# Will this change to a Trainium2 kernel pass its check?

The kernel runs 3 model parts in a row (mamba780, stable3, mt5d) on the 8 cores of one Trainium2 chip. It is written with Tile and Bass and kept as a source tree under src/, which a build step joins into one file. The check builds it, runs it in the instruction-level simulator with the race detector on, and compares the outputs with a reference. The source before the change passes.

## The change

~~~diff
--- a/src/common/clock.py
+++ b/src/common/clock.py
@@ -1,10 +1,11 @@
 from src.common.arena import BF16
 COLUMNS = 256
-def warm(g, bank, count):
+def warm(g, bank, count, behind=None):
     k, out = g.consts, g.arena.bank(bank)[:, :COLUMNS]
-    for _ in range(count):
+    if behind is not None:
+        g.nc.tensor.matmul(out, k.ident[:], behind[:, 0, :128].unsqueeze(1).to_broadcast([128, 2, 128]), start=True, stop=True)
+    for _ in range(count - 1):
         g.nc.tensor.matmul(out, k.ident[:], k.ones32[:].bitcast(BF16), start=True, stop=True)
-    if count:
-        g.pe.up(g.nc.tensor.matmul(out, k.ident[:], k.ones32[:].bitcast(BF16), start=True, stop=True))
-        g.finished(k.ident, k.ones32, g.arena.pairs[bank // 2])
+    g.pe.up(g.nc.tensor.matmul(out, k.ident[:], k.ones32[:].bitcast(BF16), start=True, stop=True))
+    g.finished(k.ident, k.ones32, g.arena.pairs[bank // 2], *(() if behind is None else (behind,)))
 
--- a/src/mamba780/norm.py
+++ b/src/mamba780/norm.py
@@ -1,5 +1,6 @@
 from concourse import mybir
 from src.common.arena import BF16
+from src.common.clock import warm
 from src.mamba780 import config as c
 Act, Alu = mybir.ActivationFunctionType, mybir.AluOpType
 def norm(g, p, at):
@@ -16,6 +17,8 @@
             nc.vector.wait_ge(*at.early)
         gain = p.g_a[:, 6 * half:6 * half + 6].unsqueeze(2).to_broadcast([128, 6, 128])
         at.xt = dve.up(nc.vector.tensor_tensor(p.xt[:, 6 * half:6 * half + 6, :], ps[:, :768].rearrange("p (k t) -> p k t", k=6), gain, Alu.mult))
+    nc.tensor.wait_ge(pool.sem, at.ready["after32"])
+    warm(g, 5, 6)
     nc.scalar.wait_ge(*at.x)
     squares = act.up(nc.scalar.activation(p.junk[:], p.x[:], Act.Square, accum_out=p.ssq[:]))
     nc.scalar.wait_ge(pool.sem, at.ready["ident"])
--- a/src/schedule.py
+++ b/src/schedule.py
@@ -24,14 +24,14 @@
     with g.section("mamba in"):
         at.x = g.stream.vectors("m_x", nc.scalar, [(m.x, m.x[:], ins["mamba780_x"][:, :])])
         at.early = g.stream.vectors("m_early", nc.scalar, m_load.early(m, ins))
+        at.rows = g.stream.vectors("rows", nc.scalar, g.vectors.loads)
         at.pid = nc.sync.partition_id()
+        at.late = g.stream.vectors("m_late", nc.sync, m_load.late(m, ins, at.pid))
         at.w_pair = g.stream.vectors("m_pair", nc.sync, m_load.pair(m, ins))
         m_load.gate(g, m, ins, at)
-        at.late = g.stream.vectors("m_late", nc.sync, m_load.late(m, ins, at.pid))
-        at.rows = g.stream.vectors("rows", nc.sync, g.vectors.loads)
         m_load.weights(g, m, ins, at, at.pid)
         s_load.cache(g, s.k, ins["stable3_k_past"], range(1))
-        g.stream.vectors("s_vectors", nc.sync, s_load.vectors(s, ins))
+        s_vectors = g.stream.vectors("s_vectors", nc.sync, s_load.vectors(s, ins))
         s_load.cache(g, s.k, ins["stable3_k_past"], range(1, 12))
         s_load.projections(g, s, ins)
         switch(g, LOG_EXP)
@@ -39,9 +39,11 @@
         at.cleared = links.clear(g, m)
         queries.clear(g, s)
         masks.masks(g, s, at)
+        s_norm.constants(g, s, s_vectors)
         conv.diagonals(g, m, at, range(3, 5), at.early, 7)
         m_norm.norm(g, m, at)
         decay.steps(g, m, at)
+        warm(g, 5, 4)
         switch(g, EXP_TANH)
         conv.diagonals(g, m, at, range(0, 3), at.late, 6)
         at.pair = conv.conv(g, m, at, m.w_pair, at.w_pair, (3, 2), (4, 5))
@@ -51,8 +53,11 @@
         links.links(g, m, at)
         conv.skips(g, m, at)
         at.val = conv.conv(g, m, at, m.w_val, at.w_val, (0, 3), (6, 7))
+        warm(g, 5, 5)
         links.weighted(g, m, at)
+        warm(g, 5, 3)
         mix.mix(g, m, at)
+        warm(g, 5, 3)
         mix.parts(g, m, at)
         switch(g, LOG_EXP)
     x.deal(m.every[:].bitcast(INT32), m.mine[:].bitcast(INT32), "R p S c -> S p R c")
@@ -69,7 +74,9 @@
     with g.section("attention"):
         own = s_load.residual(g, s, m.y0, nc.gpsimd.partition_id())
         s_norm.stats(g, s, at, m.y0)
+        warm(g, 2, 14, m.y0)
         s_norm.norm(g, s, at, m.y0)
+        warm(g, 2, 4)
         project.project(g, s, at)
         v_loads = s_load.cache(g, s.v, ins["stable3_v_past"], range(8))
         nc.sync.wait_ge(*own)
@@ -79,12 +86,12 @@
         t_load.heads(g, ins, at.pid, ("w_q", "w_k", "w_v"), (t.wq, t.wk, t.wv))
         s_load.rest_weights(g, s, ins, at.pid)
         values.clear(g, s, at)
-        project.turn(g, s, at, 0)
+        project.turn(g, s, at)
+        project.product(g, s, at)
         queries.queries(g, s, at)
         scores.scores(g, s, at, 0)
         scored = [at.scored]
-        project.turn(g, s, at, 1)
-        project.product(g, s, at)
+        project.spread(g, s, at)
         softmax.new_scores(g, s, at)
         scores.rows(g, s, at, 0, scored[0])
         scores.scores(g, s, at, 1)
--- a/src/stable3/norm.py
+++ b/src/stable3/norm.py
@@ -2,24 +2,31 @@
 from src.common.arena import BF16
 from src.stable3 import config as c
 Act, Alu, Axis = mybir.ActivationFunctionType, mybir.AluOpType, mybir.AxisListType
+def constants(g, p, ticket):
+    nc, pool = g.nc, g.pool
+    nc.gpsimd.wait_ge(*ticket)
+    pool.up(nc.gpsimd.tensor_scalar(p.turn[:, 1, :c.ROT], p.turn[:, 1, :c.ROT], -1.0, None, Alu.mult))
+    pool.up(nc.gpsimd.tensor_copy(p.gain[:], p.gb[:]))
+    g.finished(p.turn, p.gain, p.gb)
 def stats(g, p, at, y0):
     nc, k, act, dve, pool = g.nc, g.consts, g.act, g.dve, g.pool
     x = y0[:].rearrange("p r c -> p (r c)")
-    at.sin = pool.up(nc.gpsimd.tensor_scalar(p.turn[:, 1, :c.ROT], p.turn[:, 1, :c.ROT], -1.0, None, Alu.mult))
-    at.gain = pool.up(nc.gpsimd.tensor_copy(p.gain[:], p.gb[:]))
     sums = at.arrived = dve.up(nc.vector.tensor_reduce(p.sums[:], x.rearrange("p (i c) -> p i c", i=3), Axis.X, Alu.add))
     nc.vector.wait_ge(dve.sem, sums)
     mean = dve.up(nc.vector.scalar_tensor_tensor(p.sums[:], p.sums[:], 1.0, p.weights[:], Alu.mult, Alu.mult, accum_out=p.mean[:]))
-    nc.scalar.wait_ge(dve.sem, mean)
     for i, span in enumerate((slice(0, c.REPEAT), slice(c.REPEAT, c.INNER))):
-        squares = act.up(nc.scalar.activation(p.h[:, span], x[:, span], Act.Square, bias=p.mean[:], accum_out=p.sq[:, i:i + 1]))
+        squares = act.up(nc.scalar.activation(p.h[:, span], x[:, span], Act.Square, accum_out=p.sq[:, i:i + 1]))
+    nc.vector.wait_ge(dve.sem, mean)
+    square = dve.up(nc.vector.tensor_tensor(p.mean2[:], p.mean[:], p.mean[:], Alu.mult))
     nc.vector.wait_ge(act.sem, squares)
     var = dve.up(nc.vector.scalar_tensor_tensor(p.var[:], p.sq[:, 0:1], 2.0, p.sq[:, 1:2], Alu.mult, Alu.add))
+    nc.vector.wait_ge(dve.sem, var)
+    var = dve.up(nc.vector.scalar_tensor_tensor(p.var[:], p.var[:], 1.0 / c.D, p.mean2[:], Alu.mult, Alu.subtract))
     nc.scalar.wait_ge(dve.sem, var)
-    log = act.up(nc.scalar.activation(p.log[:], p.var[:], Act.Ln, scale=1.0 / c.D, bias=k.eps6[:]))
+    log = act.up(nc.scalar.activation(p.log[:], p.var[:], Act.Ln, bias=k.eps6[:]))
     nc.scalar.wait_ge(act.sem, log)
     at.rstd = act.up(nc.scalar.activation(p.rstd[:], p.log[:], Act.Exp, scale=-0.5))
-    g.finished(y0, p.sums, p.weights, p.mean, p.h, p.sq, p.var, p.log, p.rstd, p.turn, p.gain, p.gb, k.eps6)
+    g.finished(y0, p.sums, p.weights, p.mean, p.h, p.sq, p.var, p.mean2, p.log, p.rstd, k.eps6)
 def norm(g, p, at, y0):
     nc, k, pe, act, dve, pool = g.nc, g.consts, g.pe, g.act, g.dve, g.pool
     x = y0[:].rearrange("p r c -> p (r c)")
@@ -27,8 +34,6 @@
     for out, cols in ((slice(0, c.INNER), slice(0, c.INNER)), (slice(c.INNER, c.D), slice(0, c.REPEAT))):
         at.h = dve.up(nc.vector.tensor_scalar(p.h[:, out], x[:, cols], p.mean[:], p.rstd[:], Alu.add, Alu.mult))
     nc.tensor.wait_ge(dve.sem, at.h)
-    nc.vector.wait_ge(pool.sem, at.gain)
-    nc.scalar.wait_ge(pool.sem, at.gain)
     for bank, tiles in ((0, range(0, 6)), (1, range(6, 14)), (5, range(14, c.KT))):
         ps = g.arena.bank(bank, BF16)
         for i, kt in enumerate(tiles):
--- a/src/stable3/plan.py
+++ b/src/stable3/plan.py
@@ -15,9 +15,9 @@
         take(second, "every", [c.HEAD, 32 * c.B + 32], BF16)
         for name, shape, dtype in (
             ("gb", [128, 2, c.KT], BF16), ("gain", [128, 2, c.KT], F32), ("turn", [c.B, 2, 2 * c.ROT], BF16),
-            ("sums", [128, 3], F32), ("weights", [128, 3], F32), ("mean", [128, 1], F32), ("sq", [128, 2], F32), ("var", [128, 1], F32),
+            ("sums", [128, 3], F32), ("weights", [128, 3], F32), ("mean", [128, 1], F32), ("sq", [128, 2], F32), ("var", [128, 1], F32), ("mean2", [128, 1], F32),
             ("log", [128, 1], F32), ("rstd", [128, 1], F32),
-            ("ht", [128, c.KT, c.B], BF16), ("q", [c.B, c.HEADS, 2 * c.PAD + c.HEAD], BF16), ("k_new", [c.B, c.HEADS, c.HEAD], BF16), ("straight", [c.B, 2, c.HEADS, 2 * c.ROT], F32), ("swap", [c.B, 2, c.HEADS, 2, c.ROT], F32),
+            ("ht", [128, c.KT, c.B], BF16), ("q", [c.B, c.HEADS, 2 * c.PAD + c.HEAD], BF16), ("k_new", [c.B, c.HEADS, c.HEAD], BF16), ("straight", [c.B, 2, c.HEADS, 2 * c.ROT], F32), ("swap", [c.B, 2, c.HEADS, 2, c.ROT], F32), ("k_raw", [c.B, c.HEADS, c.HEAD], F32),
             ("v_new", [c.B, c.OWN], BF16), ("s_new", [c.B, c.HEADS], F32),
             ("new", [128, c.THIRDS], F32), ("top", [128, c.THIRDS], F32), ("shift_by", [128, c.THIRDS], F32), ("total", [128, c.THIRDS], F32),
             ("p_new", [128, c.THIRDS], F32), ("inverse", [128, c.THIRDS], F32),
--- a/src/stable3/project.py
+++ b/src/stable3/project.py
@@ -12,33 +12,39 @@
                                     start=kt == 0, stop=kt == c.KT - 1)
     at.qkv = pe.up(last)
     g.finished(p.ht, *p.w, *g.arena.pairs[1:3])
-def turn(g, p, at, i):
+def turn(g, p, at):
     nc, pe, act, dve = g.nc, g.pe, g.act, g.dve
-    ps = g.arena.bank(2 + i)[:c.B, :c.OWN].rearrange("p (h e) -> p h e", h=c.HEADS)
-    out = p.k_new[:] if i else p.q[:, :, c.PAD:c.PAD + c.HEAD]
+    nc.scalar.wait_ge(pe.sem, at.qkv)
+    at.k_raw = act.up(nc.scalar.copy(p.k_raw[:].rearrange("p h e -> p (h e)"), g.arena.bank(3)[:c.B, :c.OWN]))
+    act.up(nc.scalar.copy(p.v_new[:], g.arena.bank(4)[:c.B, :c.OWN]))
     nc.vector.wait_ge(pe.sem, at.qkv)
-    nc.vector.wait_ge(g.pool.sem, at.sin)
+    at.turned = rotate(g, p, nc.vector, dve, g.arena.bank(2)[:c.B, :c.OWN].rearrange("p (h e) -> p h e", h=c.HEADS), p.q[:, :, c.PAD:c.PAD + c.HEAD], 0)
+    g.finished(p.q, p.k_raw, p.v_new, p.turn, p.straight, p.swap, *g.arena.pairs[1:3])
+def rotate(g, p, engine, count, source, out, i):
     shape = [c.B, c.HEADS, 2 * c.ROT]
-    dve.up(nc.vector.tensor_tensor(p.straight[:, i], ps[:, :, :2 * c.ROT], p.turn[:, 0, :].unsqueeze(1).to_broadcast(shape), Alu.mult))
+    count.up(engine.tensor_tensor(p.straight[:, i], source[:, :, :2 * c.ROT], p.turn[:, 0, :].unsqueeze(1).to_broadcast(shape), Alu.mult))
     for s in range(2):
         sin = p.turn[:, 1, c.ROT * s:c.ROT * (s + 1)].unsqueeze(1).to_broadcast([c.B, c.HEADS, c.ROT])
-        crossed = dve.up(nc.vector.tensor_tensor(p.swap[:, i, :, s, :], ps[:, :, c.ROT * (1 - s):c.ROT * (2 - s)], sin, Alu.mult))
-    plain = dve.up(nc.vector.tensor_copy(out[:, :, 2 * c.ROT:], ps[:, :, 2 * c.ROT:]))
-    nc.vector.wait_ge(dve.sem, crossed)
-    at.turned = dve.up(nc.vector.tensor_tensor(out[:, :, :2 * c.ROT], p.straight[:, i], p.swap[:, i].rearrange("p h s r -> p h (s r)"), Alu.add))
-    g.finished(p.k_new if i else p.q, p.turn, p.straight, p.swap, g.arena.pairs[1])
+        crossed = count.up(engine.tensor_tensor(p.swap[:, i, :, s, :], source[:, :, c.ROT * (1 - s):c.ROT * (2 - s)], sin, Alu.mult))
+    count.up(engine.tensor_copy(out[:, :, 2 * c.ROT:], source[:, :, 2 * c.ROT:]))
+    engine.wait_ge(count.sem, crossed)
+    return count.up(engine.tensor_tensor(out[:, :, :2 * c.ROT], p.straight[:, i], p.swap[:, i].rearrange("p h s r -> p h (s r)"), Alu.add))
 def product(g, p, at):
-    nc, pe, act, dve = g.nc, g.pe, g.act, g.dve
-    nc.scalar.wait_ge(pe.sem, at.qkv)
-    act.up(nc.scalar.copy(p.v_new[:], g.arena.bank(4)[:c.B, :c.OWN]))
-    nc.vector.wait_ge(dve.sem, at.turned)
-    both = dve.up(nc.vector.tensor_tensor(p.product[:], p.q[:, :, c.PAD:c.PAD + c.HEAD], p.k_new[:], Alu.mult))
-    nc.vector.wait_ge(dve.sem, both)
+    nc, act, dve, pool = g.nc, g.act, g.dve, g.pool
+    nc.gpsimd.wait_ge(act.sem, at.k_raw)
+    turned = rotate(g, p, nc.gpsimd, pool, p.k_raw[:], p.k_new[:], 1)
+    nc.gpsimd.wait_ge(pool.sem, turned)
+    nc.gpsimd.wait_ge(dve.sem, at.turned)
+    at.product = pool.up(nc.gpsimd.tensor_tensor(p.product[:], p.q[:, :, c.PAD:c.PAD + c.HEAD], p.k_new[:], Alu.mult))
+    g.finished(p.q, p.k_raw, p.k_new, p.turn, p.straight, p.swap, p.product)
+def spread(g, p, at):
+    nc, dve = g.nc, g.dve
+    nc.vector.wait_ge(g.pool.sem, at.product)
     summed = dve.up(nc.vector.tensor_reduce(p.s_new[:], p.product[:], Axis.X, Alu.add))
     nc.vector.wait_ge(dve.sem, summed)
     shape = [c.B, 2, 16, 2]
     new = p.s_new[:].rearrange("p (a l) -> p a l", a=2).unsqueeze(2).to_broadcast(shape)
     for q in range(2):
         at.s_spread = dve.up(nc.vector.tensor_tensor(p.s_spread[:, q], p.by_seq[:, q].unsqueeze(1).unsqueeze(3).to_broadcast(shape), new, Alu.mult))
-    g.finished(p.v_new, p.q, p.k_new, p.product, p.s_new, p.s_spread, p.by_seq, g.arena.pairs[2])
+    g.finished(p.product, p.s_new, p.s_spread, p.by_seq)
 
--- a/src/stable3/scores.py
+++ b/src/stable3/scores.py
@@ -5,7 +5,7 @@
     for ready in at.qb.values():
         nc.tensor.wait_ge(*ready)
     if n == 1:
-        nc.tensor.wait_ge(dve.sem, at.turned)
+        nc.tensor.wait_ge(g.act.sem, at.k_raw)
     elif n == 2:
         nc.tensor.wait_ge(dve.sem, at.st[0])
     for i in range(c.IN_THIRD):
~~~

## Review

The diff adds warm calls, moves the rows load to the scalar queue and the late load ahead of the pair load on sync, moves the gain copy into s_norm.constants, and drops the mean bias from Square. The first hunk in src/schedule.py reorders loads in the section "mamba in". What surrounds the hunks there: which calls stand before and after each warm(g, 5, ...) and warm(g, 2, ...)?

~~~text
$ cat -n src/schedule.py | sed -n '1,80p'
1	from types import SimpleNamespace
2	from concourse import mybir
3	import concourse.bass as bass
4	from src.common import consts
5	from src.common.clock import warm
6	from src.common.tables import EXP_TANH, LOG_EXP, switch
7	from src.mamba780 import conv, decay, finish, gate, links, mix
8	from src.mamba780 import load as m_load
9	from src.mamba780 import norm as m_norm
10	from src.mt5d import add_out, cross_attention, forward, own_attention, prepare, source
11	from src.mt5d import load as t_load
12	from src.mt5d import norm as t_norm
13	from src.stable3 import config as sc
14	from src.stable3 import keys, masks, out, project, queries, scores, softmax, values
15	from src.stable3 import load as s_load
16	from src.stable3 import norm as s_norm
17	Engine = mybir.EngineType
18	ORDERED = {Engine.PE, Engine.Activation, Engine.DVE, Engine.Pool}
19	INT32 = mybir.dt.int32
20	def by_core(columns):
21	    return columns.rearrange("t (r c) -> t r c", r=8)
22	def mamba(g, m, s, t, at, x, ins, outs, turns):
23	    nc = g.nc
24	    with g.section("mamba in"):
25	        at.x = g.stream.vectors("m_x", nc.scalar, [(m.x, m.x[:], ins["mamba780_x"][:, :])])
26	        at.early = g.stream.vectors("m_early", nc.scalar, m_load.early(m, ins))
27	        at.pid = nc.sync.partition_id()
28	        at.w_pair = g.stream.vectors("m_pair", nc.sync, m_load.pair(m, ins))
29	        m_load.gate(g, m, ins, at)
30	        at.late = g.stream.vectors("m_late", nc.sync, m_load.late(m, ins, at.pid))
31	        at.rows = g.stream.vectors("rows", nc.sync, g.vectors.loads)
32	        m_load.weights(g, m, ins, at, at.pid)
33	        s_load.cache(g, s.k, ins["stable3_k_past"], range(1))
34	        g.stream.vectors("s_vectors", nc.sync, s_load.vectors(s, ins))
35	        s_load.cache(g, s.k, ins["stable3_k_past"], range(1, 12))
36	        s_load.projections(g, s, ins)
37	        switch(g, LOG_EXP)
38	        at.ready = consts.build(g)
39	        at.cleared = links.clear(g, m)
40	        queries.clear(g, s)
41	        masks.masks(g, s, at)
42	        conv.diagonals(g, m, at, range(3, 5), at.early, 7)
43	        m_norm.norm(g, m, at)
44	        decay.steps(g, m, at)
45	        switch(g, EXP_TANH)
46	        conv.diagonals(g, m, at, range(0, 3), at.late, 6)
47	        at.pair = conv.conv(g, m, at, m.w_pair, at.w_pair, (3, 2), (4, 5))
48	        decay.fade(g, m, at)
49	        at.vectors = g.vectors.turn(g, at.rows, 7)
50	        gate.gate(g, m, at)
51	        links.links(g, m, at)
52	        conv.skips(g, m, at)
53	        at.val = conv.conv(g, m, at, m.w_val, at.w_val, (0, 3), (6, 7))
54	        links.weighted(g, m, at)
55	        mix.mix(g, m, at)
56	        mix.parts(g, m, at)
57	        switch(g, LOG_EXP)
58	    x.deal(m.every[:].bitcast(INT32), m.mine[:].bitcast(INT32), "R p S c -> S p R c")
59	    with g.section("turn a"):
60	        turns.turn("ADADADADADADADAD")
61	    with g.section("mamba out"):
62	        finish.finish(g, m, at)
63	    x.gather(m.y0[:], m.y[:], "R p c -> S p R c")
64	    nc.gpsimd.dma_start(out=by_core(outs[0][:, :]), in_=m.y0[:])
65	    with g.section("turn b"):
66	        turns.turn("ADADADADADADAD")
67	def stable(g, m, s, t, at, x, ins, outs, turns):
68	    nc = g.nc
69	    with g.section("attention"):
70	        own = s_load.residual(g, s, m.y0, nc.gpsimd.partition_id())
71	        s_norm.stats(g, s, at, m.y0)
72	        s_norm.norm(g, s, at, m.y0)
73	        project.project(g, s, at)
74	        v_loads = s_load.cache(g, s.v, ins["stable3_v_past"], range(8))
75	        nc.sync.wait_ge(*own)
76	        nc.sync.wait_ge(g.pe.sem, at.h_read)
77	        v_loads += s_load.cache(g, s.v, ins["stable3_v_past"], range(8, 12))
78	        s_load.head_weights(g, s, ins, at.pid)
79	        t_load.heads(g, ins, at.pid, ("w_q", "w_k", "w_v"), (t.wq, t.wk, t.wv))
80	        s_load.rest_weights(g, s, ins, at.pid)
~~~

The first new warm follows m_norm.norm's ident work; the others sit after decay.steps, conv.conv, links.weighted and mix.mix, and in the attention section. Hazard A: warm reads k.ident and k.ones32 behind a wait on at.ready["after32"], a name in the diff, set by consts.build at line 38 of src/schedule.py. Which count does after32 hold, and which writes come before it?

~~~text
$ cat -n src/common/consts.py | sed -n '1,60p'
1	from concourse import mybir
2	from src.common.arena import BF16, F32
3	Alu = mybir.AluOpType
4	class Consts:
5	    def __init__(self, region):
6	        self.tensors = []
7	        def take(name, shape, dtype):
8	            return region.take(name, shape, dtype, self.tensors)
9	        self.ident = take("ident", [128, 128], BF16)
10	        self.ident32 = take("ident32", [128, 128], F32)
11	        self.ones32 = take("ones32", [128, 128], F32)
12	        self.upto32 = take("upto32", [128, 128], F32)
13	        self.after32 = take("after32", [128, 128], F32)
14	        self.eps5 = take("eps5", [128, 1], F32)
15	        self.eps6 = take("eps6", [128, 1], F32)
16	        self.ones = take("ones", [128, 1], BF16)
17	def build(program):
18	    nc, k, pool, ready = program.nc, program.consts, program.pool, {}
19	    for tensor, value in ((k.eps5, 1e-5), (k.eps6, 1e-6), (k.ones, 1.0)):
20	        pool.up(nc.gpsimd.memset(tensor[:], value))
21	    for name, sign, compare in (("ident", 1, Alu.is_equal), ("ident32", 1, Alu.is_equal), ("ones32", 0, None),
22	                                ("upto32", 1, Alu.is_ge), ("after32", -1, Alu.is_gt)):
23	        out = getattr(k, name)[:]
24	        filled = ready[name] = pool.up(nc.gpsimd.memset(out, 1.0))
25	        if compare:
26	            nc.gpsimd.wait_ge(pool.sem, filled)
27	            ready[name] = pool.up(nc.gpsimd.affine_select(out, out, [[sign, 128]], compare, 0.0, base=0, channel_multiplier=-sign))
28	    program.finished(*k.tensors)
29	    return ready
~~~

after32 is the last table filled in src/common/consts.py lines 21 to 27, so its count stands after the increments of ident and ones32 on the same pool semaphore; hazard A has its producer. Hazard B: the new warm(g, 5, 6) writes bank 5 inside norm, a hunk of src/mamba780/norm.py. Which banks does norm use before and after it, and who waits for them?

~~~text
$ cat -n src/mamba780/norm.py | sed -n '1,55p'
1	from concourse import mybir
2	from src.common.arena import BF16
3	from src.mamba780 import config as c
4	Act, Alu = mybir.ActivationFunctionType, mybir.AluOpType
5	def norm(g, p, at):
6	    nc, k, pe, act, dve, pool = g.nc, g.consts, g.pe, g.act, g.dve, g.pool
7	    nc.tensor.wait_ge(pool.sem, at.ready["ident"])
8	    nc.tensor.wait_ge(*at.x)
9	    for half in range(2):
10	        ps = g.arena.bank(half, BF16)
11	        for i in range(6):
12	            turned = nc.tensor.transpose(ps[:, 128 * i:128 * i + 128], p.x[:, 6 * half + i::c.KT], k.ident[:])
13	        done = pe.up(turned)
14	        nc.vector.wait_ge(pe.sem, done)
15	        if half == 0:
16	            nc.vector.wait_ge(*at.early)
17	        gain = p.g_a[:, 6 * half:6 * half + 6].unsqueeze(2).to_broadcast([128, 6, 128])
18	        at.xt = dve.up(nc.vector.tensor_tensor(p.xt[:, 6 * half:6 * half + 6, :], ps[:, :768].rearrange("p (k t) -> p k t", k=6), gain, Alu.mult))
19	    nc.scalar.wait_ge(*at.x)
20	    squares = act.up(nc.scalar.activation(p.junk[:], p.x[:], Act.Square, accum_out=p.ssq[:]))
21	    nc.scalar.wait_ge(pool.sem, at.ready["ident"])
22	    nc.scalar.wait_ge(act.sem, squares)
23	    log = act.up(nc.scalar.activation(p.log[:], p.ssq[:], Act.Ln, scale=1.0 / c.D, bias=k.eps5[:]))
24	    nc.scalar.wait_ge(act.sem, log)
25	    at.rstd = act.up(nc.scalar.activation(p.rstd[:], p.log[:], Act.Exp, scale=-0.5))
26	    nc.vector.wait_ge(pool.sem, at.ready["after32"])
27	    nc.vector.wait_ge(act.sem, at.rstd)
28	    diag = dve.up(nc.vector.tensor_scalar(p.rdiag[:], k.ident32[:], p.rstd[:], None, Alu.mult))
29	    nc.tensor.wait_ge(dve.sem, diag)
30	    ps = g.arena.bank(2)[:, :128]
31	    done = pe.up(nc.tensor.matmul(ps, k.ones32[:], p.rdiag[:], start=True, stop=True))
32	    nc.vector.wait_ge(pe.sem, done)
33	    at.rb = dve.up(nc.vector.tensor_copy(p.rb[:], ps))
34	    g.finished(p.x, p.xt, p.g_a, p.junk, p.ssq, p.log, p.rstd, p.rdiag, p.rb, k.ident, k.ident32, k.ones32, k.eps5, *g.arena.pairs[:2])
~~~

norm in src/mamba780/norm.py writes banks 0, 1 and 2 (lines 10 and 30), not 5, so the first warm meets no bank of norm. Following hazard B through the warms after decay, conv, weighted and mix, and the attention warm in bank 2: which lines in src/ take a bank or end a pair, and which of them lie in the files called around those warms?

~~~text
$ grep -rnE 'arena\.(bank|pairs)|banks?\b.*=|warm\(' src
src/stable3/norm.py:33:        ps = g.arena.bank(bank, BF16)
src/stable3/norm.py:37:        (nc.scalar if bank == 1 else nc.vector).wait_ge(pe.sem, at.h_read)
src/stable3/norm.py:40:            if bank == 1:
src/stable3/norm.py:44:    g.finished(y0, p.mean, p.h, p.rstd, p.gain, p.ht, k.ident, g.arena.pairs[0], g.arena.pairs[2])
src/stable3/queries.py:13:        bank = (0, 1, 5)[i % 3]
src/stable3/queries.py:14:        ps = g.arena.bank(bank, BF16)[:, :2 * c.HEADS * c.B]
src/stable3/queries.py:24:        free[bank] = at.qb[letter] = count.sem, count.up(copy(p.qb[:, 2 * i:2 * i + 2].rearrange("p i h b -> p (i h b)"), ps))
src/stable3/queries.py:25:    g.finished(p.q, p.qb, k.ident, g.arena.pairs[0], g.arena.pairs[2])
src/stable3/values.py:17:    ps = g.arena.bank(6)[:c.B, :c.HEADS]
src/stable3/values.py:22:    g.finished(p.p_spread, p.by_pair, p.p_new, p.by_head, p.new_diag, k.ident32, g.arena.pairs[3])
src/stable3/values.py:25:    mix = g.arena.bank(5)[:, :c.HEADS * c.B].rearrange("p (h b) -> p b h", h=c.HEADS)
src/stable3/values.py:38:    g.finished(p.pb, *p.v[2 * n:2 * n + 2], g.arena.pairs[2])
src/stable3/values.py:41:    mix = g.arena.bank(5)[:c.HEAD, :c.HEADS * c.B].rearrange("p (h b) -> p h b", h=c.HEADS)
src/stable3/values.py:48:    g.finished(p.v_new, p.new_diag, p.mix, g.arena.pairs[2])
src/stable3/project.py:11:            last = nc.tensor.matmul(g.arena.bank(2 + i)[:c.B, :c.OWN], p.ht[:, kt, :], tile[:, i, kt % c.GROUP, :],
src/stable3/project.py:14:    g.finished(p.ht, *p.w, *g.arena.pairs[1:3])
src/stable3/project.py:17:    ps = g.arena.bank(2 + i)[:c.B, :c.OWN].rearrange("p (h e) -> p h e", h=c.HEADS)
src/stable3/project.py:29:    g.finished(p.k_new if i else p.q, p.turn, p.straight, p.swap, g.arena.pairs[1])
src/stable3/project.py:33:    act.up(nc.scalar.copy(p.v_new[:], g.arena.bank(4)[:c.B, :c.OWN]))
src/stable3/project.py:43:    g.finished(p.v_new, p.q, p.k_new, p.product, p.s_new, p.s_spread, p.by_seq, g.arena.pairs[2])
src/stable3/scores.py:4:    banks = g.arena.pairs[n % 2]
src/stable3/scores.py:23:    banks = g.arena.pairs[n % 2]
src/stable3/scores.py:27:        src = banks[quad, :].rearrange("p (i s a l q) -> p q a s i l", s=c.LOW, a=2, l=2, q=2)[:, quarter // 2, quarter % 2]
src/stable3/softmax.py:7:    ps = g.arena.bank(6)[:, :c.THIRDS]
src/stable3/softmax.py:12:    g.finished(p.s_spread, p.third, p.new, p.by_side, p.mask, g.arena.pairs[3])
src/stable3/out.py:5:    ps = g.arena.bank(bank)[:, :cols.stop - cols.start]
src/stable3/out.py:9:    g.finished(p.every, weights, g.arena.pairs[bank // 2])
src/stable3/out.py:13:    g.dve.up(g.nc.vector.tensor_tensor(y[:, cols], g.arena.bank(bank)[:c.B, :cols.stop - cols.start], x[:, cols], Alu.add))
src/stable3/out.py:14:    g.finished(y, x, g.arena.pairs[bank // 2])
src/stable3/keys.py:7:    def turn(self, engines, warm_bank=None):
src/stable3/keys.py:17:            ps = g.arena.bank(6 + side, BF16)
src/stable3/keys.py:24:                warm(g, warm_bank, 2)
src/stable3/keys.py:29:        g.finished(g.consts.ident, g.arena.pairs[3], *self.p.k[start:-(-self.count // c.TURNS)])
src/mamba780/mix.py:7:    ps = g.arena.bank(4)[:, :c.OWN].rearrange("p (m t) -> p m t", m=c.TILES)
src/mamba780/mix.py:21:    g.finished(p.skip_diag, p.ut, p.vd, p.link, p.mg, p.m, p.m2, p.sg, p.sgo, g.arena.pairs[2])
src/mamba780/mix.py:27:        ps = g.arena.bank(bank)[:, :2 * c.OUT]
src/mamba780/mix.py:34:    ps = g.arena.bank(5)[:, :1]
src/mamba780/mix.py:41:    g.finished(p.w_o, p.mg, p.m2, p.mine, k.ones, *g.arena.pairs[:3])
src/mamba780/norm.py:10:        ps = g.arena.bank(half, BF16)
src/mamba780/norm.py:30:    ps = g.arena.bank(2)[:, :128]
(107 lines in all)
~~~

queries, project, scores and mix share banks with the warms: queries.py line 13 takes 0, 1 and 5, scores.py line 4 takes pair 0 or 1, and mix.py line 34 takes bank 5; the listing stopped at 40 of 107 lines, so it is incomplete. Hazard B in mix.py: does bank 4 or 5 there hold a live result when warm(g, 5, 3) runs before and after mix.mix?

~~~text
$ cat -n src/mamba780/mix.py | sed -n '1,45p'
1	from concourse import mybir
2	from src.common.arena import F32
3	from src.mamba780 import config as c
4	Act, Alu = mybir.ActivationFunctionType, mybir.AluOpType
5	def mix(g, p, at):
6	    nc, pe, act, dve = g.nc, g.pe, g.act, g.dve
7	    ps = g.arena.bank(4)[:, :c.OWN].rearrange("p (m t) -> p m t", m=c.TILES)
8	    nc.tensor.wait_ge(dve.sem, at.skip)
9	    nc.tensor.wait_ge(dve.sem, at.vd)
10	    for m in range(c.TILES):
11	        nc.tensor.matmul(ps[:, m, :], p.skip_diag[:, m, :], p.ut[:, m, :], start=True, stop=False)
12	        for e in range(2):
13	            last = nc.tensor.matmul(ps[:, m, :], p.vd[:, 2 * m + e, :], p.link[:, 2 * m + e, :], start=False, stop=e == 1)
14	    done = pe.up(last)
15	    nc.vector.wait_ge(pe.sem, done)
16	    nc.vector.wait_ge(dve.sem, at.sg)
17	    at.mg = dve.up(nc.vector.tensor_tensor(p.mg[:], ps, p.sgo[:], Alu.mult))
18	    m = dve.up(nc.vector.tensor_tensor(p.m[:], ps, p.sg[:], Alu.mult))
19	    nc.scalar.wait_ge(dve.sem, m)
20	    at.m2 = act.up(nc.scalar.activation(p.m2[:], p.m[:], Act.Square))
21	    g.finished(p.skip_diag, p.ut, p.vd, p.link, p.mg, p.m, p.m2, p.sg, p.sgo, g.arena.pairs[2])
22	def parts(g, p, at):
23	    nc, k, pe, act, dve = g.nc, g.consts, g.pe, g.act, g.dve
24	    nc.tensor.wait_ge(*at.w_o)
25	    nc.tensor.wait_ge(dve.sem, at.mg)
26	    for i, bank in enumerate((0, 1, 2, 3)):
27	        ps = g.arena.bank(bank)[:, :2 * c.OUT]
28	        for m in range(c.TILES):
29	            last = nc.tensor.matmul(ps, p.mg[:, m, :], p.w_o[:, m, 2 * c.OUT * i:2 * c.OUT * (i + 1)], start=m == 0, stop=m == c.TILES - 1)
30	        done = pe.up(last)
31	        out, count, copy = p.mine[:, 2 * i:2 * i + 2, :c.OUT], *((act, nc.scalar.copy) if i % 2 else (dve, nc.vector.tensor_copy))
32	        (nc.scalar if i % 2 else nc.vector).wait_ge(pe.sem, done)
33	        count.up(copy(out, ps.rearrange("p (s c) -> p s c", s=2)))
34	    ps = g.arena.bank(5)[:, :1]
35	    nc.tensor.wait_ge(act.sem, at.m2)
36	    for m in range(c.TILES):
37	        last = nc.tensor.matmul(ps, p.m2[:, m, :], k.ones[:], start=m == 0, stop=m == c.TILES - 1)
38	    done = pe.up(last)
39	    nc.vector.wait_ge(pe.sem, done)
40	    dve.up(nc.vector.tensor_copy(p.mine[:, :, c.OUT:].bitcast(F32), ps.unsqueeze(1).to_broadcast([128, 8, 1])))
41	    g.finished(p.w_o, p.mg, p.m2, p.mine, k.ones, *g.arena.pairs[:3])
~~~

The diff removes the vector and scalar engines' waits for the gain in src/stable3/norm.py and gives warm bank 2 in the attention section. Hazard C: which waits now stand before the reads of p.gain, and does Square in stats still sit behind a wait for the vector engine's work?

~~~text
$ cat -n src/stable3/norm.py | sed -n '1,45p'
1	from concourse import mybir
2	from src.common.arena import BF16
3	from src.stable3 import config as c
4	Act, Alu, Axis = mybir.ActivationFunctionType, mybir.AluOpType, mybir.AxisListType
5	def stats(g, p, at, y0):
6	    nc, k, act, dve, pool = g.nc, g.consts, g.act, g.dve, g.pool
7	    x = y0[:].rearrange("p r c -> p (r c)")
8	    at.sin = pool.up(nc.gpsimd.tensor_scalar(p.turn[:, 1, :c.ROT], p.turn[:, 1, :c.ROT], -1.0, None, Alu.mult))
9	    at.gain = pool.up(nc.gpsimd.tensor_copy(p.gain[:], p.gb[:]))
10	    sums = at.arrived = dve.up(nc.vector.tensor_reduce(p.sums[:], x.rearrange("p (i c) -> p i c", i=3), Axis.X, Alu.add))
11	    nc.vector.wait_ge(dve.sem, sums)
12	    mean = dve.up(nc.vector.scalar_tensor_tensor(p.sums[:], p.sums[:], 1.0, p.weights[:], Alu.mult, Alu.mult, accum_out=p.mean[:]))
13	    nc.scalar.wait_ge(dve.sem, mean)
14	    for i, span in enumerate((slice(0, c.REPEAT), slice(c.REPEAT, c.INNER))):
15	        squares = act.up(nc.scalar.activation(p.h[:, span], x[:, span], Act.Square, bias=p.mean[:], accum_out=p.sq[:, i:i + 1]))
16	    nc.vector.wait_ge(act.sem, squares)
17	    var = dve.up(nc.vector.scalar_tensor_tensor(p.var[:], p.sq[:, 0:1], 2.0, p.sq[:, 1:2], Alu.mult, Alu.add))
18	    nc.scalar.wait_ge(dve.sem, var)
19	    log = act.up(nc.scalar.activation(p.log[:], p.var[:], Act.Ln, scale=1.0 / c.D, bias=k.eps6[:]))
20	    nc.scalar.wait_ge(act.sem, log)
21	    at.rstd = act.up(nc.scalar.activation(p.rstd[:], p.log[:], Act.Exp, scale=-0.5))
22	    g.finished(y0, p.sums, p.weights, p.mean, p.h, p.sq, p.var, p.log, p.rstd, p.turn, p.gain, p.gb, k.eps6)
23	def norm(g, p, at, y0):
24	    nc, k, pe, act, dve, pool = g.nc, g.consts, g.pe, g.act, g.dve, g.pool
25	    x = y0[:].rearrange("p r c -> p (r c)")
26	    nc.vector.wait_ge(act.sem, at.rstd)
27	    for out, cols in ((slice(0, c.INNER), slice(0, c.INNER)), (slice(c.INNER, c.D), slice(0, c.REPEAT))):
28	        at.h = dve.up(nc.vector.tensor_scalar(p.h[:, out], x[:, cols], p.mean[:], p.rstd[:], Alu.add, Alu.mult))
29	    nc.tensor.wait_ge(dve.sem, at.h)
30	    nc.vector.wait_ge(pool.sem, at.gain)
31	    nc.scalar.wait_ge(pool.sem, at.gain)
32	    for bank, tiles in ((0, range(0, 6)), (1, range(6, 14)), (5, range(14, c.KT))):
33	        ps = g.arena.bank(bank, BF16)
34	        for i, kt in enumerate(tiles):
35	            turned = nc.tensor.transpose(ps[:, 128 * i:128 * i + 128], p.h[:, kt::c.KT], k.ident[:])
36	        at.h_read = pe.up(turned)
37	        (nc.scalar if bank == 1 else nc.vector).wait_ge(pe.sem, at.h_read)
38	        for i, kt in enumerate(tiles):
39	            src, gain, bias = ps[:, 128 * i + 32:128 * i + 128], p.gain[:, 0, kt:kt + 1], p.gain[:, 1, kt:kt + 1]
40	            if bank == 1:
41	                at.ht_act = act.up(nc.scalar.activation(p.ht[:, kt, :], src, Act.Identity, scale=gain, bias=bias))
42	            else:
43	                at.ht_dve = dve.up(nc.vector.tensor_scalar(p.ht[:, kt, :], src, gain, bias, Alu.mult, Alu.add))
44	    g.finished(y0, p.mean, p.h, p.rstd, p.gain, p.ht, k.ident, g.arena.pairs[0], g.arena.pairs[2])
~~~

mix writes bank 4 at lines 11 to 13 and parts writes bank 5 at line 37, after the last warm of this section, and reads it at line 40, so those lines leave no bank 5 result live across warm. norm.py line 13 was what ordered Square after the vector engine; the diff drops it. Hazard D: p.k_raw and p.mean2 are new, and p.gain and p.turn are written earlier. Where does src/stable3/plan.py place them and beside which tiles?

~~~text
$ cat -n src/stable3/plan.py | sed -n '1,60p'
1	from src.common.arena import BF16, F32
2	from src.stable3 import config as c
3	class Plan:
4	    def __init__(self, r):
5	        def take(region, name, shape, dtype):
6	            tensor = region.take("s_" + name, shape, dtype)
7	            setattr(self, name, tensor)
8	        keys, values, first, second, third = (x.again() for x in (r.keys, r.values, r.first, r.second, r.third))
9	        self.k = [keys.take(f"s_k{i}", [128, c.IN_TILE * c.ROW], BF16) for i in range(c.PAIRS // c.IN_TILE)]
10	        self.v = [values.take(f"s_v{i}", [128, c.IN_TILE * c.ROW], BF16) for i in range(c.PAIRS // c.IN_TILE)]
11	        self.w = [third.take(f"s_w{i}", [128, 3, c.GROUP, c.OWN], BF16) for i in range(c.KT // c.GROUP)]
12	        take(first, "wo_head", [c.HEAD, 32, c.HEAD_OUT], BF16)
13	        take(first, "wo_rest", [c.HEAD, 32, c.REST_OUT], BF16)
14	        take(r.values.again(49920), "h", [128, c.D], BF16)
15	        take(second, "every", [c.HEAD, 32 * c.B + 32], BF16)
16	        for name, shape, dtype in (
17	            ("gb", [128, 2, c.KT], BF16), ("gain", [128, 2, c.KT], F32), ("turn", [c.B, 2, 2 * c.ROT], BF16),
18	            ("sums", [128, 3], F32), ("weights", [128, 3], F32), ("mean", [128, 1], F32), ("sq", [128, 2], F32), ("var", [128, 1], F32),
19	            ("log", [128, 1], F32), ("rstd", [128, 1], F32),
20	            ("ht", [128, c.KT, c.B], BF16), ("q", [c.B, c.HEADS, 2 * c.PAD + c.HEAD], BF16), ("k_new", [c.B, c.HEADS, c.HEAD], BF16), ("straight", [c.B, 2, c.HEADS, 2 * c.ROT], F32), ("swap", [c.B, 2, c.HEADS, 2, c.ROT], F32),
21	            ("v_new", [c.B, c.OWN], BF16), ("s_new", [c.B, c.HEADS], F32),
22	            ("new", [128, c.THIRDS], F32), ("top", [128, c.THIRDS], F32), ("shift_by", [128, c.THIRDS], F32), ("total", [128, c.THIRDS], F32),
23	            ("p_new", [128, c.THIRDS], F32), ("inverse", [128, c.THIRDS], F32),
24	            ("by_seq", [c.B, 2, 16], F32),
25	            ("third", [c.B, c.THIRDS], F32),
26	            ("by_pair", [128, 16, 2], F32),
27	            ("by_head", [128, 2, 2], F32),
28	            ("by_side", [128, 2], F32),
29	            ("x_head", [c.B, c.HEAD_OUT], BF16), ("x_rest", [c.B, c.REST_OUT], BF16),
30	        ):
31	            take(r.rest, name, shape, dtype)
32	        work = r.third.again()
33	        for name, shape, dtype in (
34	            ("product", [c.B, c.HEADS, c.HEAD], F32), ("s_spread", [c.B, 2, 2, 16, 2], F32), ("qb", [128, 12, c.HEADS, c.B], BF16),
35	            ("mask", [128, c.LOW, 2, 16], F32), ("st", [128, c.THIRDS, c.SPAN], F32), ("e", [128, c.THIRDS, c.SPAN], BF16), ("p", [128, c.THIRDS, c.SPAN], BF16),
36	            ("pb", [128, c.THIRDS, c.LOW, c.IN_THIRD, 2 * c.HEADS], BF16), ("p_spread", [128, c.THIRDS, 32], F32),
37	            ("new_diag", [c.B, c.HEADS, c.B], BF16), ("mix", [c.HEAD, c.HEADS, c.B], BF16),
38	            ("y_head", [c.B, c.HEAD_OUT], BF16), ("y_rest", [c.B, c.REST_OUT], BF16),
39	        ):
40	            take(work, name, shape, dtype)
41	        self.spare = work
42	        self.gaps = [second, first, r.rest]
~~~

plan.py line 31 puts gain, turn, gb and the small tiles in r.rest, and lines 32 to 34 put product first in r.third, where line 11 also puts the weights w. That leaves the size of r.rest open for k_raw and mean2. Hazards D and E: where are the regions sized and the gaps taken up, and where are gather, vectors and finished defined, and at.arrived, at.sin and at.gain waited on?

~~~text
$ grep -rnE 'Region\(|\.again\(|class |def (vectors|gather|finished|take|section|loads|again|residual)|\.gaps|\.spare|at\.(arrived|gain|sin)\b|rest *=|rest=' src
src/main.py:28:        t = DecoderPlan(arena, s.spare, s.gaps)
src/stable3/norm.py:8:    at.sin = pool.up(nc.gpsimd.tensor_scalar(p.turn[:, 1, :c.ROT], p.turn[:, 1, :c.ROT], -1.0, None, Alu.mult))
src/stable3/norm.py:9:    at.gain = pool.up(nc.gpsimd.tensor_copy(p.gain[:], p.gb[:]))
src/stable3/norm.py:10:    sums = at.arrived = dve.up(nc.vector.tensor_reduce(p.sums[:], x.rearrange("p (i c) -> p i c", i=3), Axis.X, Alu.add))
src/stable3/norm.py:30:    nc.vector.wait_ge(pool.sem, at.gain)
src/stable3/norm.py:31:    nc.scalar.wait_ge(pool.sem, at.gain)
src/stable3/project.py:20:    nc.vector.wait_ge(g.pool.sem, at.sin)
src/stable3/plan.py:3:class Plan:
src/stable3/plan.py:5:        def take(region, name, shape, dtype):
src/stable3/plan.py:8:        keys, values, first, second, third = (x.again() for x in (r.keys, r.values, r.first, r.second, r.third))
src/stable3/plan.py:14:        take(r.values.again(49920), "h", [128, c.D], BF16)
src/stable3/plan.py:32:        work = r.third.again()
src/stable3/plan.py:41:        self.spare = work
src/stable3/plan.py:42:        self.gaps = [second, first, r.rest]
src/stable3/load.py:3:def vectors(p, ins):
src/stable3/load.py:30:def residual(g, p, y0, pid):
src/stable3/keys.py:4:class Keys:
src/mamba780/plan.py:3:class Plan:
src/mamba780/plan.py:6:        work = r.values.again()
src/mamba780/plan.py:7:        def take(region, name, shape, dtype):
src/mamba780/plan.py:10:        first, second = r.first.again(), r.second.again()
src/mamba780/plan.py:33:        inbox = r.values.again(55040)
src/mamba780/finish.py:8:    sq = at.arrived = dve.up(nc.vector.tensor_reduce(p.sq[:], p.every[:, :, c.OUT:].bitcast(F32).rearrange("p r c -> p (r c)"), Axis.X, Alu.add))
src/common/section.py:1:class Count:
src/common/section.py:8:class Program:
src/common/section.py:13:    def section(self, name):
src/common/section.py:15:    def finished(self, *tensors):
src/common/section.py:19:class Section:
src/common/arena.py:5:class Region:
src/common/arena.py:8:    def again(self, skip=0):
src/common/arena.py:9:        return Region(self.arena, self.start + skip, self.end)
src/common/arena.py:10:    def take(self, name, shape, dtype, owner=None):
src/common/arena.py:21:class Arena:
src/common/arena.py:27:            setattr(self, name, Region(self, start, end))
src/common/stream.py:2:class Stream:
src/common/stream.py:23:    def vectors(self, name, engine, loads, *sources):
src/common/consts.py:4:class Consts:
src/common/consts.py:7:        def take(name, shape, dtype):
src/common/vectors.py:3:class Vectors:
src/common/exchange.py:2:class Exchange:
(47 lines in all)
~~~

src/common/exchange.py, stream.py, arena.py and section.py hold the definitions; seven further lines were cut off. In src/stable3/norm.py the removed wait of line 13 was the scalar engine's, while Square reads y0, which line 63 of src/schedule.py names in x.gather. Hazard E, which weighs most: which engines does gather make wait for the arrival of y0, now that the scalar and tensor engines read it directly?

~~~text
$ cat -n src/common/exchange.py | sed -n '1,75p'
1	ALL = [list(range(8))]
2	class Exchange:
3	    def __init__(self, collective):
4	        self.cc, self.sems = collective, iter(collective.sems)
5	    def gather(self, every, mine, pattern):
6	        sem = next(self.sems)
7	        count = self.cc.remote_dma_broadcast_einops(every, mine, remote_sem=sem, repeat=pattern)
8	        self.cc.wait_inc(sem, count, acquire=[every])
9	    def deal(self, every, mine, pattern):
10	        sem = next(self.sems)
11	        count = self.cc.remote_dma_broadcast_einops(every, mine, remote_sem=sem, rearrange=pattern)
12	        self.cc.wait_inc(sem, count, acquire=[every])
~~~

gather in src/common/exchange.py lines 5 to 8 names no engine: it hands y0 to wait_inc in acquire. The lines do not show which engines wait. What does the library's wait_inc say about who waits?

~~~text
$ grep -rnE 'def wait_inc|acquire' lib/concourse
(library or docs, not printed)
~~~

Which engines wait stays open. Hazard F: the diff makes Pool wait on the s_vectors ticket and moves rows to the scalar queue. How does stream.vectors count its loads, and can its engine or semaphore hold up a waiter?

~~~text
$ cat -n src/common/stream.py | sed -n '1,60p'
1	DEPTH = 8
2	class Stream:
3	    def __init__(self, tc):
4	        self.tc, self.nc = tc, tc.nc
5	        self.ring = [tc.alloc_semaphore(f"load{i}") for i in range(DEPTH)]
6	        self.counts, self.issued, self.done = [0] * DEPTH, 0, None
7	        self.flight = DEPTH
8	    def enter(self, done):
9	        self.counts, self.done = [0] * DEPTH, done
10	    def load(self, tensor, out, source):
11	        slot = self.issued % DEPTH
12	        sem = self.ring[slot]
13	        if self.counts[slot]:
14	            self.nc.sync.wait_ge(sem, self.counts[slot])
15	        before = (self.issued - self.flight) % DEPTH
16	        if self.flight < DEPTH and self.counts[before]:
17	            self.nc.sync.wait_ge(self.ring[before], self.counts[before])
18	        self.nc.sync.dma_start(out=out, in_=source).then_inc(sem, 16)
19	        self.issued += 1
20	        self.counts[slot] += 16
21	        self.done[(sem, self.counts[slot])] = [tensor[:]]
22	        return sem, self.counts[slot]
23	    def vectors(self, name, engine, loads, *sources):
24	        sem, count = self.tc.alloc_semaphore(name), 16 * len(loads)
25	        for _, out, source in loads:
26	            engine.dma_start(out=out, in_=source).then_inc(sem, 16)
27	        self.done[(sem, count)] = [t[:] for t in {id(t): t for t in [*sources, *(t for t, _, _ in loads)]}.values()]
28	        return sem, count
~~~

Hazards D and E remain: src/common/arena.py lines 21 to 27 cut the regions, and src/common/section.py lines 13 to 19 define section and finished. Where does the rest region begin and end, against which limit is take checked, and what does a section do about waits at its entry?

~~~text
$ grep -rnE 'arena\.py|rest|start|end|assert|section|critical|finished|ordered|ORDERED|tile_|release|yield' src/common
src/common/clock.py:6:        g.nc.tensor.matmul(out, k.ident[:], k.ones32[:].bitcast(BF16), start=True, stop=True)
src/common/clock.py:8:        g.pe.up(g.nc.tensor.matmul(out, k.ident[:], k.ones32[:].bitcast(BF16), start=True, stop=True))
src/common/clock.py:9:        g.finished(k.ident, k.ones32, g.arena.pairs[bank // 2])
src/common/section.py:13:    def section(self, name):
src/common/section.py:15:    def finished(self, *tensors):
src/common/section.py:18:                self.open.done.setdefault((count.sem, count.n), []).extend(t[:] for t in tensors)
src/common/section.py:22:        self.guard = program.tc.tile_critical(name=name, done=self.done)
src/common/arena.py:6:    def __init__(self, arena, start, end):
src/common/arena.py:7:        self.arena, self.start, self.end, self.at = arena, start, end, start
src/common/arena.py:9:        return Region(self.arena, self.start + skip, self.end)
src/common/arena.py:15:        assert at + count <= self.end, f"{name}: {at + count - self.end} bytes too many"
src/common/arena.py:19:            owner.append(tensor)
src/common/arena.py:26:        for name, (start, end) in memory.SPANS.items():
src/common/arena.py:27:            setattr(self, name, Region(self, start, end))
src/common/stream.py:18:        self.nc.sync.dma_start(out=out, in_=source).then_inc(sem, 16)
src/common/stream.py:26:            engine.dma_start(out=out, in_=source).then_inc(sem, 16)
src/common/consts.py:28:    program.finished(*k.tensors)
src/common/vectors.py:11:        assert self.used <= ROWS
src/common/vectors.py:12:        self.loads.append((self.rows, self.rows[first:first + n, :], source.rearrange("(k p) -> k p", p=128)))
src/common/vectors.py:21:        g.finished(self.rows, self.columns, g.consts.ident, g.arena.pairs[bank // 2])
src/common/memory.py:8:    "rest": (195264, 211968),
~~~

The lines show rest as bytes 195264 to 211968 and take asserting the end in arena.py line 15; the shapes' constants and other takers of rest were not read. Each call of vectors has its own semaphore, and section.py line 22 passes done to a tile_critical guard. Entry waits, finished conv banks and the size of rest stay open. What does the check say of the changed kernel?

## Verdict

1. The change adds warms, moves loads and constants earlier, drops the mean from Square and gives the key rotation to Pool.
2. Tables: consts.py lines 21 to 27 fill ident and ones32 before after32 on the pool count. The new PE wait for after32 in norm covers the reads in the first warm. norm uses banks 0, 1 and 2, not 5.
3. mix writes bank 4; parts writes bank 5 after the last warm. Whether the bank 5 results in the files not opened, conv among them, were read before the warms on bank 5 is open, likely safe.
4. Square lost its wait for the vector engine (stable3/norm.py line 13). The arrival of y0 is tied by acquire in exchange.py line 8; that the section's entry orders Scalar and PE after it is likely, not read.
5. Variance: the second step waits for var, counted after mean2 on the same engine; squaring removes the sign of the mean.
6. Pool waits for k_raw, which waits for at.qkv, before product overwrites w in third. Scores 1 waits for k_raw on bank 3; the queries' wait for turned likely covers bank 2, queries.py not read in full.
7. s_vectors has its own semaphore (stream.py lines 23 to 28); a block on sync by Pool was not seen, and is open. The size of rest (memory.py line 8) for k_raw is open.
8. The weightiest risk is step 4; it likely comes out safe, so the kernel passes.

Forecast: passes.

## The check

~~~text
tile_stack_mamba780_stable3_mt5d.py: 43 modules, 1542 lines
Relative error of output 0 in the simulator: 3.768e-03
Relative error of output 1 in the simulator: 4.823e-03
Relative error of output 2 in the simulator: 7.770e-03
1 passed
~~~

## What the pass rests on

The check passed, with relative errors of 3.768e-03, 4.823e-03 and 7.770e-03. The new wait for after32 on the tensor engine guards the first read of ones32 in warm, but conv.diagonals stands before norm in src/schedule.py line 43. Which lines of src/ already make an engine wait for a count in at.ready?

~~~text
$ grep -rnE 'ready\[|at\.cleared|k\.ones32' src
src/stable3/masks.py:7:    nc.vector.wait_ge(pool.sem, at.ready["ident32"])
src/mamba780/norm.py:8:    nc.tensor.wait_ge(pool.sem, at.ready["ident"])
src/mamba780/norm.py:20:    nc.tensor.wait_ge(pool.sem, at.ready["after32"])
src/mamba780/norm.py:24:    nc.scalar.wait_ge(pool.sem, at.ready["ident"])
src/mamba780/norm.py:29:    nc.vector.wait_ge(pool.sem, at.ready["after32"])
src/mamba780/norm.py:34:    done = pe.up(nc.tensor.matmul(ps, k.ones32[:], p.rdiag[:], start=True, stop=True))
src/mamba780/norm.py:37:    g.finished(p.x, p.xt, p.g_a, p.junk, p.ssq, p.log, p.rstd, p.rdiag, p.rb, k.ident, k.ident32, k.ones32, k.eps5, *g.arena.pairs[:2])
src/mamba780/links.py:30:    nc.vector.wait_ge(pool.sem, at.cleared)
src/mamba780/conv.py:8:    nc.tensor.wait_ge(g.pool.sem, at.ready["ident"])
src/mamba780/conv.py:47:    nc.tensor.wait_ge(g.pool.sem, at.cleared)
src/schedule.py:39:        at.cleared = links.clear(g, m)
src/common/clock.py:8:        g.nc.tensor.matmul(out, k.ident[:], k.ones32[:].bitcast(BF16), start=True, stop=True)
src/common/clock.py:9:    g.pe.up(g.nc.tensor.matmul(out, k.ident[:], k.ones32[:].bitcast(BF16), start=True, stop=True))
src/common/clock.py:10:    g.finished(k.ident, k.ones32, g.arena.pairs[bank // 2], *(() if behind is None else (behind,)))
src/common/consts.py:24:        filled = ready[name] = pool.up(nc.gpsimd.memset(out, 1.0))
src/common/consts.py:27:            ready[name] = pool.up(nc.gpsimd.affine_select(out, out, [[sign, 128]], compare, 0.0, base=0, channel_multiplier=-sign))
src/mt5d/norm.py:34:    done = pe.up(nc.tensor.matmul(ps, k.ones32[:c.T, :], p.rdiag[:], start=True, stop=True))
src/mt5d/norm.py:37:    g.finished(p.rdiag, p.rb, k.ones32, g.arena.pairs[1])
~~~

The wait for at.k_raw on Pool is the other candidate, since it alone stands between the scalar copy and the key rotation in the diff. What precedes the read of k_raw in src/stable3/project.py as the file now stands, and which lines would be left if that wait were taken out?

~~~text
$ cat -n src/stable3/project.py | sed -n '1,52p'
1	from concourse import mybir
2	from src.stable3 import config as c
3	Act, Alu, Axis = mybir.ActivationFunctionType, mybir.AluOpType, mybir.AxisListType
4	def project(g, p, at):
5	    nc, pe, act, dve = g.nc, g.pe, g.act, g.dve
6	    nc.tensor.wait_ge(dve.sem, at.ht_dve)
7	    nc.tensor.wait_ge(act.sem, at.ht_act)
8	    for kt in range(c.KT):
9	        tile = p.w[kt // c.GROUP]
10	        for i in range(3):
11	            last = nc.tensor.matmul(g.arena.bank(2 + i)[:c.B, :c.OWN], p.ht[:, kt, :], tile[:, i, kt % c.GROUP, :],
12	                                    start=kt == 0, stop=kt == c.KT - 1)
13	    at.qkv = pe.up(last)
14	    g.finished(p.ht, *p.w, *g.arena.pairs[1:3])
15	def turn(g, p, at):
16	    nc, pe, act, dve = g.nc, g.pe, g.act, g.dve
17	    nc.scalar.wait_ge(pe.sem, at.qkv)
18	    at.k_raw = act.up(nc.scalar.copy(p.k_raw[:].rearrange("p h e -> p (h e)"), g.arena.bank(3)[:c.B, :c.OWN]))
19	    act.up(nc.scalar.copy(p.v_new[:], g.arena.bank(4)[:c.B, :c.OWN]))
20	    nc.vector.wait_ge(pe.sem, at.qkv)
21	    at.turned = rotate(g, p, nc.vector, dve, g.arena.bank(2)[:c.B, :c.OWN].rearrange("p (h e) -> p h e", h=c.HEADS), p.q[:, :, c.PAD:c.PAD + c.HEAD], 0)
22	    g.finished(p.q, p.k_raw, p.v_new, p.turn, p.straight, p.swap, *g.arena.pairs[1:3])
23	def rotate(g, p, engine, count, source, out, i):
24	    shape = [c.B, c.HEADS, 2 * c.ROT]
25	    count.up(engine.tensor_tensor(p.straight[:, i], source[:, :, :2 * c.ROT], p.turn[:, 0, :].unsqueeze(1).to_broadcast(shape), Alu.mult))
26	    for s in range(2):
27	        sin = p.turn[:, 1, c.ROT * s:c.ROT * (s + 1)].unsqueeze(1).to_broadcast([c.B, c.HEADS, c.ROT])
28	        crossed = count.up(engine.tensor_tensor(p.swap[:, i, :, s, :], source[:, :, c.ROT * (1 - s):c.ROT * (2 - s)], sin, Alu.mult))
29	    count.up(engine.tensor_copy(out[:, :, 2 * c.ROT:], source[:, :, 2 * c.ROT:]))
30	    engine.wait_ge(count.sem, crossed)
31	    return count.up(engine.tensor_tensor(out[:, :, :2 * c.ROT], p.straight[:, i], p.swap[:, i].rearrange("p h s r -> p h (s r)"), Alu.add))
32	def product(g, p, at):
33	    nc, act, dve, pool = g.nc, g.act, g.dve, g.pool
34	    nc.gpsimd.wait_ge(act.sem, at.k_raw)
35	    turned = rotate(g, p, nc.gpsimd, pool, p.k_raw[:], p.k_new[:], 1)
36	    nc.gpsimd.wait_ge(pool.sem, turned)
37	    nc.gpsimd.wait_ge(dve.sem, at.turned)
38	    at.product = pool.up(nc.gpsimd.tensor_tensor(p.product[:], p.q[:, :, c.PAD:c.PAD + c.HEAD], p.k_new[:], Alu.mult))
39	    g.finished(p.q, p.k_raw, p.k_new, p.turn, p.straight, p.swap, p.product)
40	def spread(g, p, at):
41	    nc, dve = g.nc, g.dve
42	    nc.vector.wait_ge(g.pool.sem, at.product)
43	    summed = dve.up(nc.vector.tensor_reduce(p.s_new[:], p.product[:], Axis.X, Alu.add))
44	    nc.vector.wait_ge(dve.sem, summed)
45	    shape = [c.B, 2, 16, 2]
46	    new = p.s_new[:].rearrange("p (a l) -> p a l", a=2).unsqueeze(2).to_broadcast(shape)
47	    for q in range(2):
48	        at.s_spread = dve.up(nc.vector.tensor_tensor(p.s_spread[:, q], p.by_seq[:, q].unsqueeze(1).unsqueeze(3).to_broadcast(shape), new, Alu.mult))
49	    g.finished(p.product, p.s_new, p.s_spread, p.by_seq)
~~~

masks.py line 7 and conv.py line 8 wait for ident32 and ident, not after32. In project.py line 34 Pool waits for at.k_raw, and lines 35 to 38 read k_raw through rotate and write product, with the wait for at.turned of line 37 later. Does the check fail once line 34 is gone, and with which message?

The wait in project.py line 34 orders Pool's rotation of the keys (line 35, reads of k_raw in lines 25, 28 and 29) after the scalar engine's copy of bank 3 into k_raw (line 18), which itself waits for at.qkv. The wait for at.turned in line 37 stands after those reads and cannot order them. Without line 34 Pool may reach k_raw before the copy of line 18 is complete, so the read can meet bytes that the copy has not written.

~~~diff
--- a/src/stable3/project.py
+++ b/src/stable3/project.py
@@ -31,7 +31,6 @@
     return count.up(engine.tensor_tensor(out[:, :, :2 * c.ROT], p.straight[:, i], p.swap[:, i].rearrange("p h s r -> p h (s r)"), Alu.add))
 def product(g, p, at):
     nc, act, dve, pool = g.nc, g.act, g.dve, g.pool
-    nc.gpsimd.wait_ge(act.sem, at.k_raw)
     turned = rotate(g, p, nc.gpsimd, pool, p.k_raw[:], p.k_new[:], 1)
     nc.gpsimd.wait_ge(pool.sem, turned)
     nc.gpsimd.wait_ge(dve.sem, at.turned)
~~~

The build should succeed and the simulator should fail at a Pool instruction of rotate, project.py line 25, reading k_raw: likely an uninitialized read or, failing that, a RaceCondition between it and the copy of line 18.

~~~text
tile_stack_mamba780_stable3_mt5d.py: 43 modules, 1541 lines
E   concourse.bass_interp.WorkerRaceCondition: Worker process crashed during simulation: 1 (exit code 1), 2 (exit code 1), 3 (exit code 1), 4 (exit code 1), 5 (exit code 1), 6 (exit code 1), 7 (exit code 1), 8 (exit code 1)
E   Worker 1 raised bass_rust.RaceCondition: Single-core race (core 0)
E   READ(timed_kernel/s_k_raw_192) without proper synchronization with prior op WRITE(timed_kernel/s_k_raw_192) which is Activation instruction #67, but this READ is only synchronized with Activation instructions through #66.
E   Prior Instruction I-1370 : ACT TensorCopy wait:S[pe]>=64 out=[dt.float32@timed_kernel/s_k_raw_192_set:[[320, 96], [1, 320]]] in=[dt.float32@pair1_set+512:[[1024, 96], [1, 320]]]  update:S[act]++1 layer=timed_kernel
E   Current Instruction I-1379 :  PL TensorTensor wait:S[s_vectors]>=96 out=[dt.float32@timed_kernel/s_straight_190_set+80:[[160, 96], [1, 80]]] in=[dt.float32@timed_kernel/s_k_raw_192_set:[[320, 96], [80, 4], [1, 20]], dt.bfloat16@timed_kernel/s_turn_178_set:[[40, 96], [0, 4], [1, 20]]] op=AluOpType.mult  update:S[pool]++1 layer=timed_kernel
E   Prior WRITE AP: PhysicalAccessPattern(ap=[[320, 96], [1, 320]], offset=0, dtype=dt.float32, dynamic_ap_info=None, memref='timed_kernel/s_k_raw_192', memsetref='timed_kernel/s_k_raw_192_set', shape_register=None, bass_ap=None)
E   Current READ AP: PhysicalAccessPattern(ap=[[320, 96], [80, 4], [1, 20]], offset=0, dtype=dt.float32, dynamic_ap_info=None, memref='timed_kernel/s_k_raw_192', memsetref='timed_kernel/s_k_raw_192_set', shape_register=None, bass_ap=None)
E   Shadow view of prior WRITE:987
E   Shadow view of current READ:1051
E   Prior Instruction Traceback:
E     File "test_sim_stack_mamba780_stable3_mt5d.py", line 1161, in test_tile_stack_mamba780_stable3_mt5d
E       _rtest()
E     File "test_sim_stack_mamba780_stable3_mt5d.py", line 867, in test_tile_stack_mamba780_stable3_mt5d
E       _ret = tile_stack_mamba780_stable3_mt5d_kernel(tc, ins, outs)
E     File "src/main.py:33, in tile_stack_mamba780_stable3_mt5d_kernel
E       schedule__run(g, m, s, t, common_exchange__Exchange(cc), ins, outs)
E     File "src/schedule.py:186, in schedule__run
E       src = schedule__stable(g, m, s, t, at, x, ins, outs, turns)
E     File "src/schedule.py:89, in schedule__stable
E       stable3_project__turn(g, s, at)
E     File "src/stable3/project.py:18, in stable3_project__turn
E       at.k_raw = act.up(nc.scalar.copy(p.k_raw[:].rearrange("p h e -> p (h e)"), g.arena.bank(3)[:stable3_config__B, :stable3_config__OWN]))
E   Current Instruction Traceback:
E     File "test_sim_stack_mamba780_stable3_mt5d.py", line 1161, in test_tile_stack_mamba780_stable3_mt5d
E       _rtest()
E     File "test_sim_stack_mamba780_stable3_mt5d.py", line 867, in test_tile_stack_mamba780_stable3_mt5d
E       _ret = tile_stack_mamba780_stable3_mt5d_kernel(tc, ins, outs)
E     File "src/main.py:33, in tile_stack_mamba780_stable3_mt5d_kernel
E       schedule__run(g, m, s, t, common_exchange__Exchange(cc), ins, outs)
E     File "src/schedule.py:186, in schedule__run
E       src = schedule__stable(g, m, s, t, at, x, ins, outs, turns)
E     File "src/schedule.py:90, in schedule__stable
E       stable3_project__product(g, s, at)
E     File "src/stable3/project.py:34, in stable3_project__product
E       turned = stable3_project__rotate(g, p, nc.gpsimd, pool, p.k_raw[:], p.k_new[:], 1)
E     File "src/stable3/project.py:25, in stable3_project__rotate
E       count.up(engine.tensor_tensor(p.straight[:, i], source[:, :, :2 * stable3_config__ROT], p.turn[:, 0, :].unsqueeze(1).to_broadcast(shape), stable3_project__Alu.mult))
E   caused by RuntimeError: in instruction I-1379: OpDebugInfo(OpDebugInfoData { op_name: None, tensorizer_id: None, filename: Some("tile_stack_mamba780_stable3_mt5d.py"), lineno: Some(1019), bass_funcname: Some("stable3_project__rotate"), kernel_name: Some("test_tile_stack_mamba780_stable3_mt5d:timed_kernel"), 
E   (The other workers' errors are in this exception's `raised`, and on stderr.)
1 failed
~~~

## Why

In src/stable3/project.py the scalar engine copies bank 3 into k_raw (line 18), and Pool rotates the keys from that tile. Pool's wait for the scalar engine's count at.k_raw (line 34) orders the two. The changed kernel passed; with that one line removed, the check raised RaceCondition on k_raw, between the copy of line 18 and Pool's read of line 25. The runs do not isolate the after32 wait, the moved loads, the mean formula or the warm banks.

In the key rotation, a wait on the count of the engine that wrote the source stood before the read in both passing versions (at.qkv for bank 3 before the change, at.k_raw for k_raw after it), and removing the latter gave the race.

Read before the verdict: src/schedule.py:1-80, src/common/consts.py:1-60, src/mamba780/norm.py:1-55, src/mamba780/mix.py:1-45, src/stable3/norm.py:1-45, src/stable3/plan.py:1-60, src/common/exchange.py:1-75, src/common/stream.py:1-60.
